# Will this change to a Trainium2 kernel pass its check?

The kernel runs 3 model parts in a row (falcon, hunyuan, whisper) on the 8 cores of one Trainium2 chip. It is written with Tile and Bass and kept as a source tree under src/, which a build step joins into one file. The check builds it, runs it in the instruction-level simulator with the race detector on, and compares the outputs with a reference. The source before the change passes.

## The change

~~~diff
--- a/src/common/layout.py
+++ b/src/common/layout.py
@@ -49,17 +49,21 @@
     mean=(3,), var=(4,), gps=(6, 7, 6), bps=(5,), xps=(6, 7),
     up=(0, 1, 2, 3, 4, 5), dn=(0, 1, 2, 3, 4, 0, 1, 2, 3, 4, 0, 1, 2, 3, 4, 0, 1, 0),
 )
-WHISPER = dict(memT=R1, w_up=R0, w_down=R2, w_coO=R0 + 22528, w_coC=R0 + 25088)
+WHISPER = dict(
+    mem0=R3 + 9856, mem1=R3 + 12416, **{f"mem{f}": R2 + 2560 * (f - 2) for f in range(2, 6)},
+    **{f"turned{f}": R2 + 10240 + 2560 * f for f in range(6)},
+    w_up=R0, w_down=R2, w_coO=R0 + 22528, w_coC=R0 + 25088,
+)
 WHISPER_EARLY = [(E1, R2), (E2, E3), (R4 + 9280, R4 + 17856)]
-WHISPER_BESIDE = [(R3, E2), (R1 + 15360, R1 + 16896), (R5, R5 + 11072), (R4 + 17856, R0), (R0 + 31744, R5),
-                  (R1 + 25344, R3), (R0 + 16896, R0 + 22528)]
+WHISPER_BESIDE = [(R3, E2), (R1, R1 + 16896), (R5, R5 + 11072), (R4 + 17856, R0), (R0 + 31744, R5), (R1 + 25344, R3),
+                  (R0 + 16896, R0 + 22528)]
 WHISPER_BEHIND = [(R1 + 16896, R1 + 25344), (R0 + 26368, R0 + 31744), (R0 + 12800, R0 + 16896), (R4, R4 + 9280),
                   (R2 + 12800, R2 + 16896), (R2 + 19712, R1)]
 WHISPER_KEPT = WHISPER_BESIDE + WHISPER_BEHIND
 WHISPER_BANKS = dict(
     lnA=(5,), hT=(7, 5), b_qkv=(2,), xres=(3,), qk=(6,), v=(7,),
     qkT=(5,), qkcT=(7,), s=(6, 5, 7), sPT=(6,), smix=(5,),
-    memT=(0, 1), kv=(2, 3, 4), kv_late=(6, 7),
+    kv=(2, 3, 4), kv_late=(6, 7),
     x=(5, 6), gram=(7,),
     cqrows=(0,), cqgb=(5,), cq=(7,), cqT=(7,), cqcT=(5,),
     cs=(0, 3), PT=(0, 3, 1, 4), norm=(0,), co=(2,), coc=(5,),
@@ -80,6 +84,9 @@
     _apart("hunyuan's first weights beside falcon's down phase", down + FALCON_KEPT + first)
     x = [(FALCON["outbuf"], FALCON["outbuf"] + 24 * KB)]
     x.append((FALCON["outbuf"] + 24 * KB, FALCON["outbuf"] + 32 * KB))
+    turned = _of(WHISPER, mem0=2560, mem1=2560, mem2=10240, turned0=15360)
+    _apart("whisper's frames beside hunyuan's self-attention", x[1:] + turned + _of(
+        HUNYUAN, zn=4096, wmod2=5632, z=4224, w_o=30976, w_cq=30976, wckv=5632, qT=24640) + EARLY + HUNYUAN_KEPT)
     norm = _of(HUNYUAN, hT=16896, zn=4096, z=4224, wmod2=5632, w_o=30976, wckv=5632, qT=8288)
     first = [span for span in first if span[1] <= R2 + 29920]
     first = [span for span in first if span[0] >= R2 + 16896 or span[1] <= R2]
@@ -88,9 +95,8 @@
               recv=33792, cAll=16896, rall=3072, x2tok=2112)
     _apart("whisper's first weights beside hunyuan's ffn", ffn + HUNYUAN_KEPT + WHISPER_EARLY)
     down = _of(HUNYUAN, part=8448, w_down=16896, hid=9216, t4=5632, o=2112, recv=33792, x2tok=2112)
-    down += _of(WHISPER, memT=15360)
     _apart("whisper's first stages beside hunyuan's down projection", down + HUNYUAN_KEPT + WHISPER_EARLY + WHISPER_BESIDE)
-    late = _of(WHISPER, memT=15360, w_up=12800, w_down=12800, w_coO=2560, w_coC=1280)
+    late = _of(WHISPER, w_up=12800, w_down=12800, w_coO=2560, w_coC=1280)
     outg = (HUNYUAN["outg"], HUNYUAN["outg"] + 2816)
     _apart("whisper's x beside its own tiles", late + WHISPER_KEPT + WHISPER_EARLY + [outg])
 
--- a/src/common/planner.py
+++ b/src/common/planner.py
@@ -115,20 +115,18 @@
     for word in words.split():
         jobs[word[0]](*map(int, word[1:]))
 class Background:
-    def __init__(self, stream, units, clash, mark):
-        self.stream, self.units, self.clash, self.mark = stream, units, clash, mark
-        self.evacuate, self.pending = None, ""
+    def __init__(self, stream, units, mark):
+        self.stream, self.units, self.mark, self.evacuate = stream, units, mark, None
         self.loads = []
     def run(self, names, load=True):
         for name in names.split():
-            assert not self.clash(self.pending, name), (self.pending, name)
             after = self.units.pop(name)()
             self.settle()
-            self.evacuate, self.pending = after, name
+            self.evacuate = after
             if self.loads and load:
                 self.stream.behind([self.loads.pop(0)], self.mark())
     def settle(self):
         if self.evacuate:
             self.evacuate()
-        self.evacuate, self.pending = None, ""
+        self.evacuate = None
 
--- a/src/hunyuan/ahead.py
+++ b/src/hunyuan/ahead.py
@@ -17,7 +17,7 @@
     k.start()
     k.m01 = k.keep("mall22", [128, 8, 22])
     return [k.m01]
-def plan_ahead(k, f, loaded):
+def plan_ahead(k, f, loaded, turned_frames):
     op, send = f.plan.op, f.plan.send
     f.plan.add_banks("tp", len(k.memory.banks["tp"]))
     alloc_stats(k)
@@ -54,9 +54,11 @@
             first = op(f"{tag}.{n}", {pe: (us, emit)}, deps, 52.5 + 0.1 * t0, opens="tp", scope="h_" + tag)
             done = op(f"{tag}.{n}.out", {engine: (us_out, out)}, [first], 4, closes=[first], scope="h_" + tag)
             turned[t0 // 2].append(done)
-    plan_qkv(k, f, op, turned, bias)
+    projected = plan_qkv(k, f, op, turned, bias)
     settled = f.settle("settle_parts", "all", f.copied[3, 3], 9.0, 8.5)
-    plan_text_kv(k, op, plan_loads(k, f, turned[NT // 2 - 1], settled), settled)
+    text, last = plan_loads(k, f, turned[NT // 2 - 1], settled)
+    plan_text_kv(k, op, text, settled)
+    turned_frames.plan(f, lambda: k.bank("tp", [128, 5, 128], BF, name="memT"), last, projected)
 def plan_text_kv(k, op, loaded, settled):
     at = lambda name, engine, us, emit, deps, prio, **kw: op(
         f"h_text.{name}", {engine: (us, emit)}, deps, prio, scope="h_text", **kw)
@@ -96,7 +98,7 @@
         ("w_cq", 4.0, w_cq, [*turned, f.down_pe[3, 0]]),
     ):
         last = ops[name] = f.load("h_" + name, size, emit, [last, *free], prio=61)
-    return ops["text"]
+    return ops["text"], ops["own_rows"]
 def plan_qkv(k, f, op, turned, bias):
     def alloc():
         alloc_norm(k)
@@ -133,4 +135,5 @@
             b = op(f"h_{tag}", {"pe": (0.27, scores)}, [out[t] for t in (i, 3)], 58, opens="tp", scope="h_" + tag)
             most = lambda u=u, i=i, s=s: max_of(k, k.units[u], i, 0, keys, s)
             op(f"h_{tag}.dve", {"dve": (0.62, most)}, [b], 6, closes=[b], scope="h_" + tag)
+    return a
 
--- a/src/hunyuan/plan.py
+++ b/src/hunyuan/plan.py
@@ -23,7 +23,7 @@
 def take_rows(k, outbuf, stored):
     k.x = [outbuf[t // 2].view(D, 4 * (t % 2), 4) for t in range(NT)]
     k.x_stored = stored
-def to_self_attention(k):
+def to_self_attention(k, frames):
     nc = k.nc
     k.Kall = k.keep("Kall", [128, 8, 2, M_TXT], BF, "early")
     k.Vall = k.keep("Vall", [128, 8, 2, 2, E + 1], BF, "early")
@@ -36,13 +36,18 @@
         mod_matvec(k, k.wm2, k.cols[0:KT], part2[:])
         k.exchange.broadcast(k.m2[:], part2[:], repeat="R p t -> S p R t")
         text_share(k)
-    self_attention(k, second, lambda: turn_vectors(k))
-def load_w_co(k, store):
+    def last():
+        turn_vectors(k)
+        frames.both(2, 0, 1)
+    self_attention(k, second, last)
+    frames.store(0, 1)
+def load_w_co(k, store, frames):
     k.stream.after_arrival("w_co", [], k.mixg[1][:])
     store()
+    frames.store(2, 3, 4, 5)
     k.wco = square(k, "w_co", rows_apart)
     k.stream.section("w_co", [k.wco.loads()])
-def to_x1(k):
+def to_x1(k, frames):
     nc = k.nc
     nc.scalar.preload_act_table_set("natural_log_exp_and_others")
     k.xpT = k.keep("xpT", [128, KT, OWN])
@@ -53,7 +58,8 @@
     mod_finish(k, k.m2[:], k.modT[:, 0:KT], k.vecT[:, 0:KT])
     residual_base(k)
     turn_mix(k, 0)
-    warm_pe(k, 3, 7)
+    for n, (f, half) in enumerate([(2, 1)] + [(f, half) for f in (3, 4, 5) for half in range(2)]):
+        frames.both(f, half, 4 + n % 2)
     turn_mix(k, 1)
     for g in range(0, KT, 4):
         o_group(k, g)
--- a/src/schedule.py
+++ b/src/schedule.py
@@ -8,18 +8,20 @@
 from src.whisper import plan as whisper
 from src.whisper.context import Whisper
 from src.whisper.loads import load_first as load_whisper
+from src.whisper.turned import Turned
 def run(program):
     f, h, w = Falcon(program), Hunyuan(program), Whisper(program)
+    frames = Turned(w)
     falcon.up_to_gelu(f)
     def ahead(*args):
         hunyuan.take_rows(h, f.outbuf, f.out)
-        return plan_ahead(h, *args)
+        plan_ahead(h, *args, frames)
     falcon.down_and_out(f, lambda: receive(h), lambda: hunyuan.plan_first(h), ahead)
-    hunyuan.to_self_attention(h)
-    hunyuan.load_w_co(h, lambda: falcon.store_last(f))
-    hunyuan.to_x1(h)
+    hunyuan.to_self_attention(h, frames)
+    hunyuan.to_x1(h, frames)
+    hunyuan.load_w_co(h, lambda: falcon.store_last(f), frames)
     hunyuan.to_x2(h)
-    hunyuan.ffn_up(h, load_next=lambda: load_whisper(w))
+    hunyuan.ffn_up(h, load_next=lambda: load_whisper(w, frames.spill))
     tiles = [*hunyuan.down_tiles(h), *whisper.receive_tiles(w)]
     program.exchange.open(Block(tiles, 13 + 20))
     whisper.take_rows(w, h.outg[0])
--- a/src/whisper/background.py
+++ b/src/whisper/background.py
@@ -1,32 +1,22 @@
 from src.common.base import ALU, BF, F32, block
 from src.common.evacuate import ACT, DVE, copy, shift
 from src.common.planner import Background
-from src.common.tensor import turn
 from src.whisper.config import HF, NF, NK
 from src.whisper.vectors import vector_units
 def background(k):
-    clash = lambda pending, name: pending[:1] == "T" and name[0] not in "TD" and pending[1] == name[1]
-    return Background(k.stream, kv_units(k), clash, lambda: k.last)
+    return Background(k.stream, kv_units(k), lambda: k.last)
 def kv_units(k):
     nc = k.nc
-    k.memT = k.at("memT", [128, NK, HF], BF)
     k.kn = k.keep("kn", [128, 2 * HF], BF)
     k.vn = k.keep("vn", [128, NF, 320], BF)
     k.b_ckf = k.keep("b_ckf", [128, 3])
     k.kv = "kv"
-    def transpose(f, half):
-        def unit():
-            pt = k.bank("memT", [128, 5, 128], BF)
-            k.last = turn(nc, [(pt[:, a, :], k.mem[f][:, 5 * half + a :: NK]) for a in range(5)], k.ident)
-            dst = k.memT[:, 5 * half : 5 * half + 5, block(f)]
-            return lambda: copy(nc, (DVE, ACT)[half], dst, pt[:])
-        return unit
     def k_heads(f, n):
         cell = {}
         dst, bias = k.kn[:, block(NF * n + f)], k.b_ckf[:, n : n + 1]
         cols = slice(192 * n, 192 * n + 128)
         def multiply(half):
-            of_mem = lambda a: k.memT[:, a, block(f)]
+            of_mem = lambda a: k.memT[f][:, a, :]
             k.last = k.w_ck.stationary(nc, cell["ps"][:], of_mem, cols, range(5 * half, 5 * half + 5))
         def first():
             cell["ps"] = k.bank(k.kv, [128, 128], F32)
@@ -45,7 +35,7 @@
             for a in range(NK):
                 for b in range(2):
                     nc.tensor.matmul(
-                        ps[64 * b : 64 * b + 64, :], lhsT=k.w_ck.row(a)[:, 128:192], rhs=k.memT[:, a, block(f + b)],
+                        ps[64 * b : 64 * b + 64, :], lhsT=k.w_ck.row(a)[:, 128:192], rhs=k.memT[f + b][:, a, :],
                         start=a == 0, stop=a == NK - 1,
                     )
             def out():
@@ -58,10 +48,10 @@
         cell = {}
         def first():
             cell["ps"] = ps = k.bank(k.kv, [128, 320], F32)
-            k.last = k.w_cv.moving(nc, ps[:], lambda a: k.memT[:, a, block(f)], ts=range(0, 5))
+            k.last = k.w_cv.moving(nc, ps[:], lambda a: k.memT[f][:, a, :], ts=range(0, 5))
         def second():
             ps = cell["ps"]
-            k.last = k.w_cv.moving(nc, ps[:], lambda a: k.memT[:, a, block(f)], ts=range(5, NK))
+            k.last = k.w_cv.moving(nc, ps[:], lambda a: k.memT[f][:, a, :], ts=range(5, NK))
             return lambda: nc.vector.tensor_tensor(out=k.vn[:, f, :], in0=ps[:], in1=k.b_cvb[:], op=ALU.add)
         return [first, second]
     k_bias, norms, own, v_bias = vector_units(k)
@@ -69,7 +59,6 @@
     for f in range(NF):
         v = v_block(f)
         for n in range(2):
-            units[f"T{f}{n}"] = transpose(f, n)
             for part, unit in zip(("a", "b", ""), k_heads(f, n)):
                 units[f"K{f}{n}{part}"] = unit
             units[f"V{f}{n}"] = v[n]
--- a/src/whisper/loads.py
+++ b/src/whisper/loads.py
@@ -5,20 +5,19 @@
 from src.whisper.config import CW, D, NF, NK, NM, UP
 def weight(k, name, cols, per=None, n=NK, **how):
     return Weight(k, name, rows_along(k.ins[name][:, :], n), n, cols, per, **how)
-def load_first(k):
+def load_first(k, spill):
     ins, early = k.ins, "early"
     k.w_qkv = [weight(k, "w_" + n, CW, frame=early) for n in "qkv"]
     k.w_ck = weight(k, "w_ck", 320, 5, frame=early)
-    k.mem = [k.ahead(f"mem{f}", [128, D], BF) for f in range(NF)]
+    k.memT = [k.ahead(f"memT{f}", [128, NK, 128], BF) for f in range(NF)]
     k.w_cv = weight(k, "w_cv", 320, 5, frame=early)
     k.w_oO = k.ahead("w_oO", [128, NC, CW], BF)
     k.w_oC = k.ahead("w_oC", [128, 2, CW], BF)
     k.w_cq = weight(k, "w_cq", CW, frame=early)
-    memr = ins["mem"][:, :].rearrange("(f p) d -> p f d", p=128)
     wo = ins["w_o"][:, :].rearrange("(i r) c -> r i c", r=320)
     mid = ins["w_o"][:, :].rearrange("(i r) c -> i r c", r=320)[:, 128:192].rearrange("i (s q) c -> i s (q c)", q=2)
     def mem(*fs):
-        return [Load(k.mem[f], [(k.mem[f][:], memr[:, f])]) for f in fs]
+        return [Load(k.memT[f], [(k.memT[f][:], spill[f])]) for f in fs]
     w_o = [Load(k.w_oO, [(k.w_oO[:, 0::2], wo[0:128]), (k.w_oO[:, 1::2], wo[192:320])])]
     w_o += [Load(k.w_oC, [(k.w_oC[:].rearrange("p q c -> p (q c)"), mid)])]
     w_qkv = [w.load(0) for w in k.w_qkv]
@@ -27,7 +26,7 @@
     k.stream.section("whisper", [vectors(k), w_qkv, mem(0) + k.w_ck.loads(), mem(1, 2)])
 def load_rest(k):
     k.stream.section("whisper_rest", k.rest)
-    k.first += [tile[:] for tile in (k.w_oO, *k.mem[1:])]
+    k.first += [tile[:] for tile in (k.w_oO, *k.memT[1:])]
 def vectors(k):
     rows = [
         ("rowsA", D, ("g_a", "b_a")), ("rowsB", D, ("g_c", "b_c", "g_m", "b_m")),
--- a/src/whisper/plan.py
+++ b/src/whisper/plan.py
@@ -72,58 +72,58 @@
     swap_c(k)
     project_qkv(k, 2)
     self_transposes(k)
-    run("T00 T01")
+    run("k_bias K00")
     self_scores(k, 0)
     self_scores(k, 1)
     evacuate_v(k)
-    run("k_bias K00a K01a D50")
+    run("K01 D50")
     self_softmax(k, 0)
     self_softmax(k, 1)
     self_mix_transpose(k, (0, 1))
     self_mix(k, (0, 1))
     gather_mixO(k)
-    run("K00b D51")
+    run("D51 K10")
     self_transposes_c(k)
-    run("T10")
+    run("D52")
     self_scores(k, 2)
-    run("T11 D52")
+    run("K11 K20")
     self_softmax(k, 2)
-    run("K01b T20")
+    run("K21")
     self_mix_transpose(k, (2,))
     self_mix(k, (2,))
     gather_mixC(k)
     row_tables(k)
     late_constants(k)
-    run("K10 K11 T21")
+    run("M0 K30")
     down.finish(3)
     down.store(1, 2, 3)
-    run("M0 own K20")
+    run("own K31")
     k.res1 = residual(k, k.xb, 4, 0, "res1")
-    o_projection(k, lambda: run("K21 T30"), lambda: run("T31"))
+    o_projection(k, lambda: run("M2"), lambda: run("K40"))
 def to_cross_mix(k, down):
     bg, run, warm = k.bg, k.bg.run, lambda n, bank: keep_warm(k, n, bank)
-    run("norms K30")
+    run("norms K41")
     down.finish(4)
-    run("T40 K31")
+    run("K50")
     fold_cq(k)
     down.finish(5)
     down.store(4, 5)
     bg.loads += late_weights(k)
-    run("T41 M2")
+    run("K51")
     spread_cq(k)
-    run("K40")
+    run("M4")
     swap_k(k, 0, 4)
     down.settle()
-    run("T50 T51 K41")
+    run("v_bias V00")
     cross_q(k)
-    run("K50 K51 M4 v_bias", load=False)
+    run("V01", load=False)
     swap_cq(k)
     cross_q_tiles(k)
     bg.settle()
     swap_k(k, 4, 6)
     k.kv = "kv_late"
     k.res2 = residual(k, k.x1f, 5, 2, "res2", more=6)
-    run("V00 V01 V10 V11")
+    run("V10 V11")
     bg.settle()
     swap_v(k, 0, 2)
     cross_scores(k, 0)
--- /dev/null
+++ b/src/whisper/turned.py
@@ -0,0 +1,39 @@
+from src.common.base import BF
+from src.common.evacuate import ACT, DVE, copy
+from src.common.planner import Later
+from src.common.stream import Load
+from src.common.tensor import turn
+from src.whisper.config import D, NF, NK
+class Turned:
+    def __init__(self, k):
+        self.k, self.mem, self.out, self.banks = k, {}, {}, {}
+        self.spill = k.nc.dram_tensor("whisper_mem_turned", [NF, 128, NK, 128], BF)
+    def load(self, *fs):
+        k, rows = self.k, self.k.ins["mem"][:, :].rearrange("(f p) d -> p f d", p=128)
+        for f in fs:
+            self.mem[f] = k.at(f"mem{f}", [128, D], BF)
+        k.stream.section(f"mem{fs[0]}", [[Load(self.mem[f], [(self.mem[f][:], rows[:, f])])] for f in fs])
+    def turn(self, f, half, bank):
+        turn(self.k.nc, [(bank[:, a, :], self.mem[f][:, 5 * half + a :: NK]) for a in range(5)], self.k.ident)
+    def copy(self, f, half, bank):
+        if half == 0:
+            self.out[f] = self.k.at(f"turned{f}", [128, NK, 128], BF)
+        copy(self.k.nc, (DVE, ACT)[half], self.out[f][:, 5 * half : 5 * half + 5, :], bank[:])
+    def both(self, f, half, at):
+        bank = self.k.bank("memT", [128, 5, 128], BF, at=at)
+        self.turn(f, half, bank)
+        self.copy(f, half, bank)
+    def store(self, *fs):
+        with self.k.nc.named_scope("store_turned"):
+            for f in fs:
+                self.k.nc.sync.dma_start(self.spill[f], self.out[f][:])
+    def plan(self, f, bank, after, free):
+        first = f.load("mem01", 0.7, lambda: self.load(0, 1), [after], prio=61)
+        f.load("mem25", 1.4, lambda: self.load(2, 3, 4, 5), [free], prio=61)
+        for t, half in ((0, 0), (0, 1), (1, 0), (1, 1)):
+            ps, name, us = Later(bank), f"memT{t}{half}", (0.5, 0.7)[half]
+            emit = lambda t=t, half=half, ps=ps: self.turn(t, half, ps.open())
+            a = f.op(name, {"pe": (0.7, emit)}, [first, free], 70, opens="tp", scope=name)
+            out = lambda t=t, half=half, ps=ps: self.copy(t, half, ps)
+            f.op(name + ".out", {(DVE, ACT)[half]: (us, out)}, [a], 7, closes=[a], scope=name)
+
~~~

## Review

The change moves Whisper's frame transposes into Hunyuan's time, spills them to a DRAM tensor and reloads them. This first look asks where the layout bases R0 to R5 and E1 to E3 lie and what the HUNYUAN and WHISPER tables hold.

~~~text
$ cat -n src/common/layout.py | sed -n '1,80p'
1	KB = 1024
2	END = 207 * KB + 512
3	SHARED = (209920, END)
4	FALCON = dict(
5	    w_up0=0, w_up1=16 * KB,
6	    x_late=0,
7	    h_in=16 * KB,
8	    w_o=32 * KB,
9	    mix_in=48 * KB,
10	    outbuf=32 * KB,
11	    own=76 * KB,
12	    h2=64 * KB,
13	    x2=80 * KB,
14	    mix_src=88 * KB,
15	    x=92 * KB, xn=100 * KB, h=108 * KB, w_qkv=124 * KB, v=148 * KB, ka=153 * KB, qa=161 * KB, pt=169 * KB,
16	    mix=181 * KB, junk=182 * KB,
17	    w_up2=92 * KB, w_up3=108 * KB, w_down1=124 * KB, w_down2=140 * KB, recv=156 * KB, part=168 * KB,
18	    rest=181 * KB,
19	)
20	FALCON_KEPT = [(189 * KB, SHARED[0])]
21	FALCON_BANKS = dict(acc=(0, 1), s0=(2,), s1=(3,), st=(4,), pv=(6, 7))
22	R4 = 0
23	R0 = R4 + 24640
24	R5 = R0 + 32768
25	E1 = R5 + 13824
26	R2 = E1 + 21440
27	R1 = R2 + 34144
28	R3 = R1 + 30976
29	E2 = R3 + 16896
30	E3 = E2 + 23904
31	HUNYUAN = dict(
32	    wmod01=R2, bm01r=R2 + 11264, wqkv=R2 + 16896, bqkvr=R2 + 28512, cond=R2 + 29568, hrows=R2 + 29920,
33	    bqkv=R2 - 1056, sq=R2 - 1568, ss=R2 - 1184, hT=R2, zn=R2 + 30048, wmod2=R3, z=R3 + 5632,
34	    w_o=R1, w_cq=R0, w_co=R2, qT=R4, kT=R4 + 3072, V=R4 + 6144, pt=R4 + 8288, mix=R4 + 22112,
35	    memx=R0 + 8128, wckv=R5 + 8192,
36	    wmod345=R0, p=R4, cpt=R4 + 4096, mix2=R4 + 7168, mix2T=R4 + 9984, q2=R4 + 12096, x2b=R4 + 13632, csq=R4 + 15744,
37	    qc=R5, cT=R5 + 3072, x2rows=R5 + 5184, rall=R5 + 8000, x2tok=R5 + 11072, cAll=R3,
38	    w_up=R1, part=R1 + 16896, w_down=R0, gate=R0 + 16896, hid=R0 + 22528,
39	    t4=R4, o=R4 + 5632, xb=R4 + 7168, u3=R4 + 17856, recv=R2, outg=R2 + 16896,
40	)
41	EARLY = [(E1, R2 - 1568), (E2, E3)]
42	HUNYUAN_KEPT = [(E3, SHARED[0])]
43	HUNYUAN_BANKS = dict(
44	    condT=(5,), modps=(6, 7, 3), b01ps=(5,), bqkvps=(6,), turnh=(4,), turnv=(0,),
45	    tp=(4, 5, 6, 7),
46	    se=(0, 1, 2, 0, 1, 5), s=(0, 1), st=(2, 4), row=(7,), pv=(6,),
47	    xot=(1, 2), mxt=(3,), acc=(0, 1, 2),
48	    cacc=(0, 1), cs=(3, 4, 7, 3, 0, 1, 4, 7), css=(2,), ctp=(5,), cpv=(6,), m2t=(2,), coacc=(0, 1, 7),
49	    mean=(3,), var=(4,), gps=(6, 7, 6), bps=(5,), xps=(6, 7),
50	    up=(0, 1, 2, 3, 4, 5), dn=(0, 1, 2, 3, 4, 0, 1, 2, 3, 4, 0, 1, 2, 3, 4, 0, 1, 0),
51	)
52	WHISPER = dict(memT=R1, w_up=R0, w_down=R2, w_coO=R0 + 22528, w_coC=R0 + 25088)
53	WHISPER_EARLY = [(E1, R2), (E2, E3), (R4 + 9280, R4 + 17856)]
54	WHISPER_BESIDE = [(R3, E2), (R1 + 15360, R1 + 16896), (R5, R5 + 11072), (R4 + 17856, R0), (R0 + 31744, R5),
55	                  (R1 + 25344, R3), (R0 + 16896, R0 + 22528)]
56	WHISPER_BEHIND = [(R1 + 16896, R1 + 25344), (R0 + 26368, R0 + 31744), (R0 + 12800, R0 + 16896), (R4, R4 + 9280),
57	                  (R2 + 12800, R2 + 16896), (R2 + 19712, R1)]
58	WHISPER_KEPT = WHISPER_BESIDE + WHISPER_BEHIND
59	WHISPER_BANKS = dict(
60	    lnA=(5,), hT=(7, 5), b_qkv=(2,), xres=(3,), qk=(6,), v=(7,),
61	    qkT=(5,), qkcT=(7,), s=(6, 5, 7), sPT=(6,), smix=(5,),
62	    memT=(0, 1), kv=(2, 3, 4), kv_late=(6, 7),
63	    x=(5, 6), gram=(7,),
64	    cqrows=(0,), cqgb=(5,), cq=(7,), cqT=(7,), cqcT=(5,),
65	    cs=(0, 3), PT=(0, 3, 1, 4), norm=(0,), co=(2,), coc=(5,),
66	    upgb=(4,), x2t=(7,), up=(0, 1, 2, 3, 4), dn=(7, 5, 0), ln3=(6,), red=(4,),
67	)
68	def _apart(what, spans):
69	    spans = sorted(spans)
70	    for (_, end), (start, _) in zip(spans, spans[1:]):
71	        assert end <= start, (what, end, start)
72	def _of(places, **sizes):
73	    return [(places[key], places[key] + size) for key, size in sizes.items()]
74	def check():
75	    for kept in (FALCON_KEPT, HUNYUAN_KEPT + EARLY, WHISPER_KEPT + WHISPER_EARLY):
76	        _apart("spans of a layer", kept + [SHARED])
77	    down = _of(FALCON, w_up0=32 * KB, outbuf=32 * KB, h2=12 * KB, own=3 * KB, x2=8 * KB, w_down1=32 * KB,
78	               recv=24 * KB, rest=8 * KB)
79	    first = _of(HUNYUAN, wmod01=11264, bm01r=5632, wqkv=11616, bqkvr=1056, cond=352, hrows=192, bqkv=1056, sq=384, ss=128)
80	    _apart("hunyuan's first weights beside falcon's down phase", down + FALCON_KEPT + first)
~~~

The lines give the bases as R4=0, R0=24640, R5=57408, E1=71232, R2=92672, R1=126816, R3=157792, E2=174688; mem2 to mem5 and turned0 to turned5 thus lie where hT, wqkv and w_co are placed. Hazards so far: overlay of those spans, the spill's write before its read. The change hangs the two frame loads and four transposes on operations defined in Hunyuan's ahead module. The loads' chain is still unseen: which operation is ops own_rows, and which operation does plan_qkv's variable a name at its end?

~~~text
$ cat -n src/hunyuan/ahead.py | sed -n '80,136p'
80	def plan_loads(k, f, turned, settled):
81	    def w_o():
82	        k.wo = square(k, "w_o", lambda src: rows_along(src, KT))
83	        k.stream.section("w_o", [k.wo.loads()])
84	    def w_cq():
85	        k.wcq = square(k, "w_cq", rows_apart)
86	        k.stream.section("w_cq", [k.wcq.loads()])
87	    def small():
88	        k.wm2, plan_m2 = plan_wmod(k, "wmod2", 22 * 128, 11 * 128)
89	        k.stream.section("first", [plan_m2, plan_late_vectors(k)])
90	    def text():
91	        k.stream.section("text", [plan_text(k)])
92	    last, ops = f.stored[2][1], {}
93	    for name, size, emit, free in (
94	        ("small", 0.6, small, [f.down_pe[3, 2]]), ("text", 2.6, text, []), ("w_o", 4.0, w_o, []),
95	        ("own_rows", 0.3, lambda: load_own_rows(k, k.nc.sync), [settled]),
96	        ("w_cq", 4.0, w_cq, [*turned, f.down_pe[3, 0]]),
97	    ):
98	        last = ops[name] = f.load("h_" + name, size, emit, [last, *free], prio=61)
99	    return ops["text"]
100	def plan_qkv(k, f, op, turned, bias):
101	    def alloc():
102	        alloc_norm(k)
103	        alloc_heads(k)
104	        alloc_attention(k)
105	    ready = op("alloc", {"dve": (1.4, alloc)}, [f.down_pe[3, 3]], 4, scope="h_alloc")
106	    out = {}
107	    for tt in range(NT):
108	        tag, where = f"qkv{tt}", ("s0", "s1")[tt % 2]
109	        at = lambda what, engine, us, emit, deps, prio, tag=tag, **kw: op(
110	            f"h_{tag}.{what}", {engine: (us, emit)}, deps, prio, scope="h_" + tag, **kw)
111	        qk, vv = Later(lambda: f.acc("acc", (128, 2, SL), name="qk")), Later(lambda w=where: f.acc(w, (128, SL), name="vv"))
112	        tq, cell = Later(lambda: k.bank("tp", [128, 4, 128], BF, name="tq")), {}
113	        def matmul(tt=tt, qk=qk, vv=vv):
114	            qkv_matmul(k, tt, qk.open(), vv.open())
115	        def bias_out(tt=tt, qk=qk, vv=vv, cell=cell):
116	            cell["z"] = k.z.next()
117	            qkv_bias(k, tt, qk.tile, vv.tile, cell["z"])
118	        def scale(cell=cell):
119	            cell["ss"] = rms_scale(k, cell["z"][:])
120	        def apply(cell=cell):
121	            cell["zn"] = k.zn.next()
122	            rms_apply(k, cell["z"][:], cell["ss"], cell["zn"][:, :, 0:E])
123	        a = at("mm", "pe", 2.95, matmul, [*turned[tt // 2], ready], 60 + tt, opens=("acc", where))
124	        b = at("bias", "dve", 0.85, bias_out, [a, bias], 4, closes=[(a, "acc"), (a, where)])
125	        c = at("rms", "act", 1.65, scale, [b], 4)
126	        d = at("norm", "dve", 0.5, apply, [c], 3)
127	        e = at("turn", "pe", 0.3, lambda tq=tq, cell=cell: qk_turn(k, cell["zn"], tq.open()), [d], 52, opens="tp")
128	        out[tt] = at("out", "act", 0.8, lambda tt=tt, tq=tq: qk_out(k, tt, tq), [e], 3, closes=[e])
129	    for n in range(2):
130	        for i in range(3):
131	            u, s, tag, keys = n, Later(lambda: k.bank("tp", [128, 512], F32, name="se")), f"max{n}{i}", range(0, 512)
132	            scores = lambda u=u, i=i, s=s: scores_of(k, k.units[u], i, keys, s.open())
133	            b = op(f"h_{tag}", {"pe": (0.27, scores)}, [out[t] for t in (i, 3)], 58, opens="tp", scope="h_" + tag)
134	            most = lambda u=u, i=i, s=s: max_of(k, k.units[u], i, 0, keys, s)
135	            op(f"h_{tag}.dve", {"dve": (0.62, most)}, [b], 6, closes=[b], scope="h_" + tag)
~~~

plan_qkv's variable a ends as the matmul operation of the last pass of the loop over range(NT), with own_rows waiting on settled. The spill is written by DMA and read back by DMA through DRAM. The question is on which queues sections go.

~~~text
$ cat -n src/common/stream.py | sed -n '1,60p'
1	from typing import NamedTuple
2	from src.common.ordering import hold, wait_for
3	RING = 24
4	class Load(NamedTuple):
5	    tile: object
6	    parts: list
7	    queue: object = None
8	def rows_of(ap):
9	    return ap.rearrange("(o n) -> o n", o=1)
10	class Stream:
11	    def __init__(self, tc):
12	        self.tc, self.nc = tc, tc.nc
13	        self.ring = [tc.alloc_semaphore(f"stream{i}") for i in range(RING)]
14	        self.turn = 0
15	    def _sem(self):
16	        self.turn += 1
17	        return self.ring[(self.turn - 1) % RING]
18	    def section(self, name, plan):
19	        nc, sems = self.nc, [self._sem() for _ in plan]
20	        total = [16 * sum(len(load.parts) for load in group) for group in plan]
21	        done = {(sem, n): [load.tile for load in group] for sem, n, group in zip(sems, total, plan)}
22	        assert len({sem.num for sem, _ in done}) == len(done), "a section takes more semaphores than the ring has"
23	        with nc.named_scope("load_" + name), self.tc.tile_critical(name="load_" + name, done=done):
24	            for sem, group in zip(sems, plan):
25	                for load in group:
26	                    for out, src in load.parts:
27	                        (load.queue or nc.sync).dma_start(out=out, in_=src).then_inc(sem, 16)
28	    def plain(self, *loads, queue=None):
29	        last = None
30	        for load in loads:
31	            for out, src in load.parts:
32	                last = (load.queue or queue or self.nc.sync).dma_start(out=out, in_=src)
33	        return last
34	    def after_arrival(self, name, loads, ap):
35	        with self.nc.named_scope("load_" + name):
36	            hold(self.nc.sync, ap)
37	            self.plain(*loads)
38	    def behind(self, loads, inst):
39	        for n, load in enumerate(loads):
40	            first = self.plain(load)
41	            if n == 0:
42	                wait_for(self.tc, first, inst, "keep bulk loads out of the exchange's way")
~~~

The lines show that sections put each load on its own queue, or on nc.sync if it has none, inside a critical block. Turned uses a Whisper object already in Hunyuan's time. The question is what the context sets at construction.

~~~text
$ cat -n src/whisper/context.py | sed -n '1,40p'
1	from src.common.arena import Memory
2	from src.common.base import ENG
3	from src.common.context import Context
4	from src.common.layout import WHISPER, WHISPER_BANKS, WHISPER_EARLY, WHISPER_KEPT
5	from src.common.topology import by_arms
6	from src.whisper.config import CW, HF, TC
7	class Whisper(Context):
8	    def __init__(self, program):
9	        memory = Memory(program.arena, WHISPER, WHISPER_KEPT, WHISPER_BANKS, early=WHISPER_EARLY)
10	        super().__init__(program, "whisper", 2, memory)
11	        self.mark = {}
12	        self.first = []
13	    def ahead(self, name, shape, dtype):
14	        tile = self.keep(name, shape, dtype, "early")
15	        self.first.append(tile[:])
16	        return tile
17	def keep_warm(k, n, bank):
18	    k.warm(n, bank, k.zeros)
19	def core_registers(k):
20	    values = dict(
21	        o_at=lambda r: 32 * (r % 2), c_at=lambda r: 128 - 128 * (r % 2), col0=lambda r: CW * r,
22	        k_at=lambda r: HF * (r % 2), t_at=lambda r: TC * (r % 2),
23	    )
24	    for name, value in by_arms(k.tc, k.nc, k.nc.tensor, ENG.PE, values).items():
25	        setattr(k, name, value)
~~~

The Whisper plan fixes which background units run and when the late loads are issued, and the change removes twelve transpose units from that list. The question is which background units run in the plan's first 80 lines.

~~~text
$ cat -n src/whisper/plan.py | sed -n '1,80p'
1	from src.common.base import BF, F32, NC
2	from src.common.handover import Rows
3	from src.whisper.background import background, swap_k, swap_v
4	from src.whisper.config import CW, D, HF, NF, NK, T, TC
5	from src.whisper.context import core_registers, keep_warm
6	from src.whisper.cross_attn import (
7	    co_projection, cross_mix, cross_norm, cross_out, cross_q, cross_q_tiles, cross_qc_tile, cross_scores,
8	    cross_softmax, cross_spread, cross_transpose, fold_cq, gather_cmix, spread_cq, swap_cq,
9	)
10	from src.whisper.loads import late_weights, load_rest
11	from src.whisper.mlp import exchange_partials, final_residual, fold_up, gather_output, mlp, reduce_columns
12	from src.whisper.project import o_projection, residual, residual_columns
13	from src.whisper.self_attn import (
14	    gather_mixC, gather_mixO, evacuate_qk, evacuate_v, ln1_normalize, ln1_transpose, project_qkv, self_mix,
15	    self_mix_transpose, self_scores, self_softmax, self_transposes, self_transposes_c, swap_c,
16	)
17	from src.whisper.vectors import constants, feature_columns, late_constants, more_constants, qkv_bias, row_tables
18	def take_rows(k, rows):
19	    k.x = rows.view(D, tokens=slice(0, T))
20	def receive_tiles(k):
21	    k.qkc_in = k.keep("qkc_in", [T, 2, 32], BF)
22	    k.cqc = k.keep("cqc", [T, 64], BF)
23	    k.MO = k.keep("MO", [128, NC, T], BF)
24	    k.MC = k.keep("MC", [128, 2, T], BF)
25	    k.X1 = k.keep("X1", [128, NK, T], BF)
26	    k.kx = k.keep("kx", [128, HF], BF)
27	    k.kco = k.keep("kco", [128, HF], BF)
28	    k.kcr = k.keep("kcr", [128, HF], BF)
29	    k.vr = k.keep("vr", [128, NF, 192], BF)
30	    k.vo = k.keep("vo", [128, NF, 128], BF)
31	    k.CO = k.keep("CO", [128, NC, T], BF)
32	    k.CM = k.keep("CM", [64, NC, TC], BF)
33	    k.X2 = k.keep("X2", [128, NK, T], BF)
34	    k.ST1 = k.keep("ST1", [T, NC, 2])
35	    k.ST2 = k.keep("ST2", [T, NC, 2])
36	    k.Y3 = k.keep("Y3", [128, NK * T], BF)
37	    k.OUT = Rows(k.keep("OUT", [T, NC, CW], BF))
38	    shared = [
39	        k.qkc_in, k.cqc, k.MO, k.MC, k.X1, k.kx, k.kcr, k.vr, k.vo, k.CO, k.CM, k.X2, k.ST1, k.ST2, k.Y3, k.OUT,
40	    ]
41	    k.first += [t[:] for t in shared if t is not k.OUT]
42	    return shared
43	def start(k):
44	    k.nc.scalar.preload_act_table_set("natural_log_exp_and_others")
45	    core_registers(k)
46	    constants(k)
47	def to_x1(k, down):
48	    k.bg = background(k)
49	    k.bg.units.update(down.units)
50	    run, warm = k.bg.run, lambda n, bank=4: keep_warm(k, n, bank)
51	    down.tile(0)
52	    down.tile(1)
53	    k.lnA, out = feature_columns(k, k.rowsA, "lnA", "lnA", F32)
54	    out()
55	    qkv_bias(k)
56	    down.finish(0)
57	    load_rest(k)
58	    down.tile(2)
59	    down.finish(1)
60	    more_constants(k)
61	    down.tile(3)
62	    ln1_normalize(k)
63	    run("D40 D41")
64	    ln1_transpose(k)
65	    run("D42")
66	    out = residual_columns(k)
67	    project_qkv(k, 0)
68	    project_qkv(k, 1)
69	    out()
70	    down.finish(2)
71	    evacuate_qk(k)
72	    swap_c(k)
73	    project_qkv(k, 2)
74	    self_transposes(k)
75	    run("T00 T01")
76	    self_scores(k, 0)
77	    self_scores(k, 1)
78	    evacuate_v(k)
79	    run("k_bias K00a K01a D50")
80	    self_softmax(k, 0)
~~~

The lines of the Whisper plan after line 80 were not in the last output, and the late_weights list with its pops remains open. The question is how many runs with loading follow late_weights in the old order.

~~~text
$ cat -n src/whisper/plan.py | sed -n '80,159p'
80	    self_softmax(k, 0)
81	    self_softmax(k, 1)
82	    self_mix_transpose(k, (0, 1))
83	    self_mix(k, (0, 1))
84	    gather_mixO(k)
85	    run("K00b D51")
86	    self_transposes_c(k)
87	    run("T10")
88	    self_scores(k, 2)
89	    run("T11 D52")
90	    self_softmax(k, 2)
91	    run("K01b T20")
92	    self_mix_transpose(k, (2,))
93	    self_mix(k, (2,))
94	    gather_mixC(k)
95	    row_tables(k)
96	    late_constants(k)
97	    run("K10 K11 T21")
98	    down.finish(3)
99	    down.store(1, 2, 3)
100	    run("M0 own K20")
101	    k.res1 = residual(k, k.xb, 4, 0, "res1")
102	    o_projection(k, lambda: run("K21 T30"), lambda: run("T31"))
103	def to_cross_mix(k, down):
104	    bg, run, warm = k.bg, k.bg.run, lambda n, bank: keep_warm(k, n, bank)
105	    run("norms K30")
106	    down.finish(4)
107	    run("T40 K31")
108	    fold_cq(k)
109	    down.finish(5)
110	    down.store(4, 5)
111	    bg.loads += late_weights(k)
112	    run("T41 M2")
113	    spread_cq(k)
114	    run("K40")
115	    swap_k(k, 0, 4)
116	    down.settle()
117	    run("T50 T51 K41")
118	    cross_q(k)
119	    run("K50 K51 M4 v_bias", load=False)
120	    swap_cq(k)
121	    cross_q_tiles(k)
122	    bg.settle()
123	    swap_k(k, 4, 6)
124	    k.kv = "kv_late"
125	    k.res2 = residual(k, k.x1f, 5, 2, "res2", more=6)
126	    run("V00 V01 V10 V11")
127	    bg.settle()
128	    swap_v(k, 0, 2)
129	    cross_scores(k, 0)
130	    cross_qc_tile(k)
131	    cross_softmax(k, 0)
132	    def value(f, load=True):
133	        run("V%d0 V%d1" % (f, f), load=load)
134	        bg.settle()
135	        swap_v(k, f, f + 1)
136	    value(2)
137	    cross_scores(k, 1)
138	    cross_softmax(k, 1)
139	    k.nc.scalar.preload_act_table_set("gelu_apprx_tanh_and_others")
140	    value(3)
141	    value(4, load=False)
142	    cross_norm(k, 0)
143	    value(5, load=False)
144	    cross_transpose(k, 0, 0)
145	    cross_transpose(k, 1, 0)
146	    cross_transpose(k, 0, 1)
147	    cross_transpose(k, 1, 1)
148	    warm(1, 6)
149	    cross_mix(k, [(g, f) for g in range(2) for f in range(4)] + [(0, 4), (1, 4)])
150	    cross_norm(k, 1)
151	    cross_spread(k)
152	    warm(1, 6)
153	    cross_mix(k, [(0, 5), (1, 5)], last=True)
154	    cross_out(k)
155	    gather_cmix(k)
156	def to_output(k):
157	    keep_warm(k, 6, 6)
158	    fold_up(k, (0, 1, 2))
159	    co_projection(k, lambda: keep_warm(k, 2, 3))
~~~

The Whisper load module holds the sections whose sources change from the input to the spill. The question is what load_first, load_rest and late_weights issue and on which queue.

~~~text
$ cat -n src/whisper/loads.py | sed -n '1,75p'
1	from src.common.base import BF, NC
2	from src.common.stream import Load
3	from src.common.vectors import rows_load, side_by_side
4	from src.common.weights import Weight, rows_along
5	from src.whisper.config import CW, D, NF, NK, NM, UP
6	def weight(k, name, cols, per=None, n=NK, **how):
7	    return Weight(k, name, rows_along(k.ins[name][:, :], n), n, cols, per, **how)
8	def load_first(k):
9	    ins, early = k.ins, "early"
10	    k.w_qkv = [weight(k, "w_" + n, CW, frame=early) for n in "qkv"]
11	    k.w_ck = weight(k, "w_ck", 320, 5, frame=early)
12	    k.mem = [k.ahead(f"mem{f}", [128, D], BF) for f in range(NF)]
13	    k.w_cv = weight(k, "w_cv", 320, 5, frame=early)
14	    k.w_oO = k.ahead("w_oO", [128, NC, CW], BF)
15	    k.w_oC = k.ahead("w_oC", [128, 2, CW], BF)
16	    k.w_cq = weight(k, "w_cq", CW, frame=early)
17	    memr = ins["mem"][:, :].rearrange("(f p) d -> p f d", p=128)
18	    wo = ins["w_o"][:, :].rearrange("(i r) c -> r i c", r=320)
19	    mid = ins["w_o"][:, :].rearrange("(i r) c -> i r c", r=320)[:, 128:192].rearrange("i (s q) c -> i s (q c)", q=2)
20	    def mem(*fs):
21	        return [Load(k.mem[f], [(k.mem[f][:], memr[:, f])]) for f in fs]
22	    w_o = [Load(k.w_oO, [(k.w_oO[:, 0::2], wo[0:128]), (k.w_oO[:, 1::2], wo[192:320])])]
23	    w_o += [Load(k.w_oC, [(k.w_oC[:].rearrange("p q c -> p (q c)"), mid)])]
24	    w_qkv = [w.load(0) for w in k.w_qkv]
25	    k.rest = [mem(3, 4), w_o + mem(5), k.w_cq.loads() + k.w_cv.loads()]
26	    k.first += [load.tile[:] for load in [*w_qkv, *k.w_ck.loads(), *k.w_cq.loads(), *k.w_cv.loads()]]
27	    k.stream.section("whisper", [vectors(k), w_qkv, mem(0) + k.w_ck.loads(), mem(1, 2)])
28	def load_rest(k):
29	    k.stream.section("whisper_rest", k.rest)
30	    k.first += [tile[:] for tile in (k.w_oO, *k.mem[1:])]
31	def vectors(k):
32	    rows = [
33	        ("rowsA", D, ("g_a", "b_a")), ("rowsB", D, ("g_c", "b_c", "g_m", "b_m")),
34	        ("rowsO", CW, ("b_o", "b_co", "b_down")), ("b_ck", 320, ("b_ck",)), ("b_cv", 320, ("b_cv",)),
35	        ("b_cq", CW, ("b_cq",)), ("b_up", UP, ("b_up",)),
36	    ]
37	    loads = []
38	    for name, width, inputs in rows:
39	        tile = k.ahead(name, [len(inputs), width], BF)
40	        setattr(k, name, tile)
41	        loads.append(rows_load(k, tile, inputs))
42	    k.b_qkv = k.ahead("b_qkv", [1, 3 * CW], BF)
43	    return loads + [side_by_side(k, k.b_qkv, ("b_q", "b_k", "b_v"), CW)]
44	def late_weights(k):
45	    k.w_coO = k.at("w_coO", [128, NC, CW], BF)
46	    k.w_coC = k.at("w_coC", [64, 4, CW], BF)
47	    wco = k.ins["w_co"][:, :].rearrange("(i r) c -> r i c", r=320)
48	    k.w_up = weight(k, "w_up", UP, 1, whole=True)
49	    k.w_down = weight(k, "w_down", D, 1, NM, whole=True)
50	    co = [Load(k.w_coO, [(k.w_coO[:, 0::2], wco[0:128])]), Load(k.w_coO, [(k.w_coO[:, 1::2], wco[192:320])])]
51	    co += [Load(k.w_coC, [(k.w_coC[:], wco[128:192])])]
52	    return co + k.w_up.loads() + k.w_down.loads(split=2)
~~~

Late loads fall from 14 pops to 10 by line order. The question is whether the shared context sets ident and stream when the object is made, so that Turned can use them early.

~~~text
$ cat -n src/common/context.py | sed -n '1,60p'
1	from src.common.arena import Arena
2	from src.common.base import F32, P
3	from src.common.constants import Constants
4	from src.common.evacuate import Drain
5	from src.common.exchange import Exchange
6	from src.common.layout import check
7	from src.common.stream import Stream
8	from src.common.tensor import warm
9	from src.common.topology import CoreIndex
10	class Program:
11	    def __init__(self, tc, ins, outs, stack):
12	        self.tc, self.nc, self.ins, self.outs = tc, tc.nc, ins, outs
13	        check()
14	        self.arena = Arena(tc, stack)
15	        self.stream = Stream(tc)
16	        stack.enter_context(tc.manual_schedule())
17	        self.exchange = Exchange(tc, stack)
18	        self.consts = Constants(tc.nc, self.arena)
19	        self.drain = Drain(tc)
20	        self.core = CoreIndex()
21	class Context:
22	    def __init__(self, program, name, out, memory):
23	        self.tc, self.nc, self.out = program.tc, program.nc, program.outs[out]
24	        self.arena, self.stream, self.exchange = program.arena, program.stream, program.exchange
25	        self.consts, self.core, self.ident = program.consts, program.core, program.consts.ident
26	        self.drain = program.drain
27	        self.ins = {k[len(name) + 1 :]: v for k, v in program.ins.items() if k.startswith(name + "_")}
28	        self.memory, self.rings = memory, {}
29	        self.at, self.bank = memory.at, memory.bank
30	    def keep(self, name, shape, dtype=F32, frame=None):
31	        return self.memory.keep(name, shape, dtype, frame)
32	    def ring(self, key, shape, dtype, n=1, frame=None):
33	        return self.memory.ring(key, shape, dtype, n, frame)
34	    def warm(self, n, bank, operand):
35	        warm(self.nc, n, [self.bank("warm", [P, 512], F32, at=bank)[:]], operand)
36	    def next(self, key, shape, dtype, n):
37	        if key not in self.rings:
38	            self.rings[key] = self.ring(key, shape, dtype, n)
39	        return self.rings[key].next()
~~~

Line 25 of context.py sets ident at construction, and line 16 fixes program order by manual_schedule. The reduced number of late-load pops remains. Does to_output read w_up in fold_up before the remaining loads are issued?

~~~text
$ cat -n src/whisper/plan.py | sed -n '154,175p'
154	    cross_out(k)
155	    gather_cmix(k)
156	def to_output(k):
157	    keep_warm(k, 6, 6)
158	    fold_up(k, (0, 1, 2))
159	    co_projection(k, lambda: keep_warm(k, 2, 3))
160	    fold_up(k, (3, 4))
161	    k.stream.behind(k.bg.loads, k.mark["x2s"])
162	    final_residual(k)
163	    keep_warm(k, 4, 6)
164	    mlp(k)
165	    exchange_partials(k)
166	    k.exchange.settle("local")
167	    keep_warm(k, 6, 5)
168	    reduce_columns(k)
169	    gather_output(k)
~~~

The MLP module holds fold_up and mlp, the readers of w_up and w_down after the cross attention. The question is which rows of w_up fold_up reads for its argument (0, 1, 2).

~~~text
$ cat -n src/whisper/mlp.py | sed -n '1,60p'
1	from src.common.base import ALU, BF, F32
2	from src.common.evacuate import ACT, DVE, copy, gelu, scale
3	from src.common.norms import rsqrt_pool
4	from src.common.ordering import hold, no_order
5	from src.common.tensor import accumulate, chain, turn
6	from src.whisper.config import CW, EPS, NK, NM, T
7	from src.whisper.project import token_sums, token_variance
8	def fold_up(k, ms):
9	    nc = k.nc
10	    if ms[0] == 0:
11	        k.upgb_ps = k.bank("upgb", [128, NM, 2], F32)
12	    for m in ms:
13	        k.w_up.stationary(nc, k.upgb_ps[:, m, :], lambda a: k.lnB[:, a, 2:4], slice(m, None, NM), last=False)
14	        nc.tensor.matmul(k.upgb_ps[:, m, :], lhsT=k.b_up[:, m::NM], rhs=k.second[:], start=False, stop=True)
15	    if ms[-1] == NM - 1:
16	        k.upGB = k.keep("upGB", [128, NM, 2])
17	        copy(nc, ACT, k.upGB[:], k.upgb_ps[:])
18	def final_residual(k):
19	    nc = k.nc
20	    pt = k.bank("x2t", [T, 2, 80], F32)
21	    turn(nc, [(pt[:, m, :], k.x2f[:, m, :]) for m in range(2)], k.identf)
22	    k.res3 = k.keep("res3", [T, CW])
23	    copy(nc, DVE, k.res3[:].rearrange("t (q m) -> t m q", m=2), pt[:])
24	def mlp(k):
25	    nc = k.nc
26	    ups = [k.bank("up", [128, T], F32) for m in range(NM)]
27	    dn = [k.bank("dn", [128, n, T], F32) for n in (5, 3, 2)]
28	    bc = k.keep("ln3_bc", [128, 2, T])
29	    dg = k.keep("ln3_dg", [T, 2, 2, T], BF)
30	    k.hid = k.keep("hid", [128, NM, T], BF)
31	    pre = k.keep("pre", [128, NM, T])
32	    bc_ps = []
33	    def diagonal_hi(c, col, act=False):
34	        dst, src = dg[:, c, 0, :], k.ident[:T, :T]
35	        scale(nc, ACT if act else DVE, dst, src, col)
36	    def diagonal_lo(c, col):
37	        nc.vector.scalar_tensor_tensor(
38	            out=dg[:, c, 1, :], in0=k.ident[:T, :T], scalar=col, in1=dg[:, c, 0, :], op0=ALU.mult, op1=ALU.subtract
39	        )
40	    def spread_matmul(c):
41	        bc_ps.append(k.bank("ln3", [128, T], F32))
42	        chain(nc, bc_ps[c][:], [(k.ones[:T, 0:128], dg[:, c, n, :]) for n in range(2)])
43	    def spread_copy(c):
44	        copy(nc, ACT, bc[:, c, :], bc_ps[c][:])
45	    def up(m):
46	        k.w_up.stationary(nc, ups[m][:], lambda a: k.X2[:, a, :], slice(m, None, NM))
47	    def center(m):
48	        nc.vector.scalar_tensor_tensor(
49	            out=pre[:, m, :], in0=bc[:, 0, :], scalar=k.upGB[:, m, 0:1], in1=ups[m][:], op0=ALU.mult,
50	            op1=ALU.add,
51	        )
52	    def activate(m):
53	        eng = nc.gpsimd if m % 2 else nc.vector
54	        eng.tensor_tensor(out=pre[:, m, :], in0=pre[:, m, :], in1=bc[:, 1, :], op=ALU.mult)
55	        gelu(nc, k.hid[:, m, :], pre[:, m, :], k.upGB[:, m, 1:2])
56	    up(0)
57	    up(1)
58	    tot, nmean = token_sums(k, k.ST2, "ln3")
59	    diagonal_hi(0, nmean, act=True)
60	    var = token_variance(k, tot, EPS)
~~~

The weight helper determines how many loads w_up and w_down contribute to the late list. The question is how many loads loads() and loads(split=2) return and whether whole makes one tile for all chunks.

~~~text
$ cat -n src/common/weights.py | sed -n '1,60p'
1	from src.common.base import BF, P
2	from src.common.stream import Load
3	from src.common.tensor import chain
4	def rows_apart(src):
5	    return src.rearrange("(t p) c -> p t c", p=P)
6	def rows_along(src, n):
7	    return src.rearrange("(p t) c -> p t c", t=n)
8	class Weight:
9	    def __init__(self, k, key, src, n, cols, per=None, whole=False, plus=0, name=None, frame=None):
10	        self.n, self.cols, self.per = n, cols, per or n
11	        self.src = src if callable(src) else lambda t0, m: src[:, t0 : t0 + m, :]
12	        def place(t0, m):
13	            if key in k.memory.places:
14	                return k.at(key, [P, m, cols], BF, name, plus + 2 * cols * t0)
15	            return k.keep(name or key, [P, m, cols], BF, frame)
16	        one, self.chunks = place(0, n) if whole else None, []
17	        for t0 in range(0, n, self.per):
18	            m = min(self.per, n - t0)
19	            tile = one if whole else place(t0, m)
20	            self.chunks.append((tile, tile[:, t0 : t0 + m, :] if whole else tile[:], t0, m))
21	    def row(self, t):
22	        _, part, t0, _ = self.chunks[t // self.per]
23	        return part[:, t - t0, :]
24	    def load(self, i, queue=None, cols=None):
25	        tile, part, t0, m = self.chunks[i]
26	        if cols is None:
27	            return Load(tile, [(part, self.src(t0, m))], queue)
28	        return Load(tile, [(part[:, :, cols], self.src(t0, m)[:, :, cols])], queue)
29	    def loads(self, split=1):
30	        if split == 1:
31	            return [self.load(i) for i in range(len(self.chunks))]
32	        width = self.cols // split
33	        ranges = [slice(lo, lo + width) for lo in range(0, self.cols, width)]
34	        return [self.load(i, cols=cols) for i in range(len(self.chunks)) for cols in ranges]
35	    def _ends(self, ts, last):
36	        return dict(first=ts[0] == 0, last=ts[-1] == self.n - 1 if last is None else last)
37	    def stationary(self, nc, out, act, cols=slice(None), ts=None, last=None):
38	        ts = ts or range(self.n)
39	        return chain(nc, out, [(self.row(t)[:, cols], act(t)) for t in ts], **self._ends(ts, last))
40	    def moving(self, nc, out, act, cols=slice(None), ts=None, last=None):
41	        ts = ts or range(self.n)
42	        return chain(nc, out, [(act(t), self.row(t)[:, cols]) for t in ts], **self._ends(ts, last))
~~~

The lines of plan.py, mlp.py and weights.py answer the question: fold_up at plan.py line 158 reads every row of w_up, and leftover loads are issued at line 161. The recount of load slots decides the forecast. Does the check report a read of w_up rows that no load has written?

## Verdict

1. The change turns the six frames during Hunyuan, spills them to DRAM and removes twelve T units from Whisper's background list.
2. Overlay: mem2-mem5 and turned0-turned5 end at R2+25600, below bqkvr; mem25 follows the last QKV matmul in the plan, and w_co is allocated after the stores. mem0 and mem1 overlap Falcon's recv; own_rows follows settle and w_o. The exact planner times were not computed.
3. Spill: the stores come before the loads in the source, and Tile makes the loads wait for earlier work on the DRAM tensor. This likely holds.
4. Decisive: Background.run pops one late load per unit run with loading on. late_weights orders 3 co loads, 10 w_up chunks (per=1, n=NK), then w_down; fold_up needs the first 13. Before: T41, M2, K40, T50, T51, K41, V00, V01, V10, V11, V20, V21, V30, V31 gave 14. Now: K51, M4, v_bias, V00, V10, V11, V20, V21, V30, V31 give 10; V01 has load=False.
5. So w_up chunks 7, 8, 9 wait for plan.py line 161, while fold_up at line 158 multiplies by all ten rows. So that read meets rows of the new tile that nothing has written.

Forecast: bad read.

## The check

~~~text
tile_stack_falcon_hunyuan_whisper.py: 52 modules, 3566 lines
E   concourse.bass_interp.WorkerFailure: Worker process crashed during simulation: 3 (exit code 1), 4 (exit code 1), 5 (exit code 1), 6 (exit code 1), 7 (exit code 1)
E   Worker 3 raised RuntimeError: Attempt to read data for sbuf tensor w_up_863_17247 (id: 504) accessed memory that's potentially conflicting with
E     - w_down_654_12976 (debug: Some(OpDebugInfo(OpDebugInfoData { op_name: None, tensorizer_id: None, filename: Some("tile_stack_falcon_hunyuan_whisper.py"), lineno: Some(138), bass_funcname: Some("common_arena__Arena.tile"), kernel_name: Some("test_tile_stack_falcon_hunyuan_whisper:timed_kernel"), 
E    [len(self.mem_ids) = 540]
E   caused by RuntimeError: in instruction I-25960: OpDebugInfo(OpDebugInfoData { op_name: None, tensorizer_id: None, filename: Some("tile_stack_falcon_hunyuan_whisper.py"), lineno: Some(510), bass_funcname: Some("common_tensor__chain"), kernel_name: Some("test_tile_stack_falcon_hunyuan_whisper:timed_kernel"), 
E   (The other workers' errors are in this exception's `raised`, and on stderr.)
1 failed
~~~

## Finding the cause

The check stops in a chain on w_up_863, whose bytes were last written through w_down_654, which agrees with w_up chunks not yet loaded at fold_up. The question is which lines carry load=False in the changed source, and which set k.last, the mark for a late load.

~~~text
$ grep -rnE 'load=False|load=load|bg\.loads|k\.last\b|self\.loads|value\(' src
src/whisper/cross_attn.py:12:    k.last = nc.tensor.matmul(rows[:], lhsT=k.second[:], rhs=k.b_cq[:], start=False, stop=True)
src/whisper/plan.py:111:    bg.loads += late_weights(k)
src/whisper/plan.py:119:    run("V01", load=False)
src/whisper/plan.py:132:    def value(f, load=True):
src/whisper/plan.py:133:        run("V%d0 V%d1" % (f, f), load=load)
src/whisper/plan.py:136:    value(2)
src/whisper/plan.py:140:    value(3)
src/whisper/plan.py:141:    value(4, load=False)
src/whisper/plan.py:143:    value(5, load=False)
src/whisper/plan.py:161:    k.stream.behind(k.bg.loads, k.mark["x2s"])
src/whisper/background.py:7:    return Background(k.stream, kv_units(k), lambda: k.last)
src/whisper/background.py:20:            k.last = k.w_ck.stationary(nc, cell["ps"][:], of_mem, cols, range(5 * half, 5 * half + 5))
src/whisper/background.py:51:            k.last = k.w_cv.moving(nc, ps[:], lambda a: k.memT[f][:, a, :], ts=range(0, 5))
src/whisper/background.py:54:            k.last = k.w_cv.moving(nc, ps[:], lambda a: k.memT[f][:, a, :], ts=range(5, NK))
src/common/topology.py:38:            engine.reg_mov(regs[name], value(rank))
src/common/topology.py:39:    largest = {name: max(value(rank) for rank in range(NC)) for name, value in values.items()}
src/common/planner.py:120:        self.loads = []
src/common/planner.py:126:            if self.loads and load:
src/common/planner.py:127:                self.stream.behind([self.loads.pop(0)], self.mark())
~~~

A late load is tied to an instruction by wait_for when it is popped, so a load placed after value(4) or value(5) must not wait on anything that depends on it. The question is what wait_for in the ordering module does.

~~~text
$ cat -n src/common/ordering.py | sed -n '1,45p'
1	from concourse import mybir
2	def wait_for(tc, inst, after, reason):
3	    info = mybir.DependencyInfo(mybir.DependencyClass.Sync, mybir.DependencyReason.DATA)
4	    tc.add_manual_dep(inst.ins, after.ins.name, info, reason=reason)
5	def no_order(tc, inst, earlier, reason):
6	    tc.declare_no_dep(inst.ins, earlier if isinstance(earlier, str) else earlier.ins, reason=reason)
7	def hold(engine, ap):
8	    return engine.keepalive_nop([engine.lower_ap(ap)])
9	def under(nc, tag, emit):
10	    def run():
11	        with nc.named_scope(tag):
12	            return emit()
13	    return run
14	def scoped(stage):
15	    def run(k, *args, **kw):
16	        tag = stage.__name__ + "_".join(str(a) for a in args if isinstance(a, (int, str)))
17	        with k.nc.named_scope(tag):
18	            return stage(k, *args, **kw)
19	    return run
~~~

The grep shows load=False in plan.py at lines 119, 141 and 143 and k.last set by the V units at background.py lines 51 and 54; wait_for only adds a dependency. Does letting value(4) and value(5) pop loads put all w_up chunks ahead of fold_up?

The message names a read of w_up whose bytes were last written through w_down, inside chain. fold_up (mlp.py line 13) reads all ten rows of w_up at plan.py line 158. Background.run pops one late load per unit run with loading on; late_weights orders 3 co loads, then 10 w_up chunks, so 13 pops must precede line 158. The old list gave 14. After the change, K51, M4, v_bias, V00, V10, V11, V20, V21, V30 and V31 give 10. Chunks 7, 8 and 9 were issued at line 161, after the read. The rewritten run lists of to_cross_mix set it off. Popping for V40, V41, V50 and V51 restores 14.

~~~diff
--- a/src/whisper/plan.py
+++ b/src/whisper/plan.py
@@ -138,9 +138,9 @@
     cross_softmax(k, 1)
     k.nc.scalar.preload_act_table_set("gelu_apprx_tanh_and_others")
     value(3)
-    value(4, load=False)
+    value(4)
     cross_norm(k, 0)
-    value(5, load=False)
+    value(5)
     cross_transpose(k, 0, 0)
     cross_transpose(k, 1, 0)
     cross_transpose(k, 0, 1)
~~~

The check should pass: fourteen late loads precede fold_up, so every w_up chunk and the first w_down piece are issued in time, and the other pieces follow at line 161 as before.

~~~text
tile_stack_falcon_hunyuan_whisper.py: 52 modules, 3566 lines
Relative error of output 0 in the simulator: 4.741e-03
Relative error of output 1 in the simulator: 5.486e-03
Relative error of output 2 in the simulator: 7.072e-03
1 passed
~~~

The fix was run again with one part left out at a time (lines of the changed kernel):
- src/whisper/plan.py:141: needed; without it: E   concourse.bass_interp.WorkerFailure: Worker process crashed during simulation: 4 (exit code 1), 5 (exit code 1), 6 (exit code 1), 7 (exit code 1)
- src/whisper/plan.py:143: needed; without it: E   concourse.bass_interp.WorkerFailure: Worker process crashed during simulation: 3 (exit code 1), 4 (exit code 1), 7 (exit code 1), 8 (exit code 1)

## Why

late_weights in src/whisper/loads.py lists three co loads, ten w_up chunks, then w_down; Background.run in src/common/planner.py pops one per unit run with loading on. In src/whisper/plan.py the old lists made fourteen pops between line 111 and fold_up at line 158; the new lists make ten, so w_up chunks 7, 8 and 9 were left to line 161, behind fold_up's reads of all ten rows. The check stopped in chain on a read of w_up potentially conflicting with w_down; the printed message does not name chain's caller. With value(4) and value(5) popping too, fourteen pops, the check passed; with either left out, twelve pops, workers crashed, though those lines name no tensor. Here the check passed with fourteen late loads popped ahead of fold_up, before the change and after the fix, and failed with ten or twelve.

Read before the verdict: src/common/layout.py:1-80, src/hunyuan/ahead.py:80-136, src/common/stream.py:1-60, src/whisper/context.py:1-40, src/whisper/plan.py:1-80, src/whisper/plan.py:80-159, src/whisper/loads.py:1-75, src/common/context.py:1-60, src/whisper/plan.py:154-175, src/whisper/mlp.py:1-60, src/common/weights.py:1-60.
